# Will this change to a Trainium2 kernel pass its check?

The kernel runs 3 model parts in a row (lintf, moonenc, read2) on the 8 cores of one Trainium2 chip. It is written with Tile and Bass and kept as a source tree under src/, which a build step joins into one file. The check builds it, runs it in the instruction-level simulator with the race detector on, and compares the outputs with a reference. The source before the change passes.

## The change

~~~diff
--- a/src/common/arena.py
+++ b/src/common/arena.py
@@ -13,11 +13,11 @@
     return out
 LINTF_FRONT = rows(
     55296,
-    *((f"x{i}", [128, 1024], BF) for i in range(6)),
+    *((f"x{g}", [128, 2, 1024], BF) for g in range(3)),
     *((f"hn{i}", [128, 1024], BF) for i in range(6)),
     ("hT", [128, 8, 768], BF),
     ("wq", [128, 8, 128], BF), ("wk", [128, 8, 128], BF), ("wv", [128, 8, 128], BF),
-    ("qT", [128, 768], BF), ("kT", [128, 768], BF), ("vaug", [128, 6, 2, 65], BF),
+    ("qz", [128, 2, 768], BF), ("kT", [128, 768], BF), ("vaug", [128, 6, 2, 65], BF),
     ("sT0", [128, 1408], BF), ("sT1", [128, 1408], BF),
     ("elu", [128, 2, 256], F32),
     ("mixn", [128, 6, 128], BF), ("mixT", [128, 768], BF),
@@ -44,7 +44,7 @@
     161792,
     ("m_n", [96, 416], BF), ("m_hT", [104, 4, 96], BF), ("m_hT_all", [104, 4, 768], BF),
     ("m_qk", [128, 6, 2, 52], BF), ("m_rot", [128, 8, 3, 2, 16], F32),
-    ("m_qkT", [52, 2, 768], BF), ("m_vaug", [128, 6, 53], BF), ("m_negm", [128, 6], BF), ("m_inv", [128, 6], F32),
+    ("m_qkT", [128, 2, 768], BF), ("m_vaug", [128, 6, 53], BF), ("m_negm", [128, 6], BF), ("m_inv", [128, 6], F32),
     ("r_gm", [128, 576], BF), ("r_go", [128, 576], BF),
 )
 MOON_LATE = rows(
--- a/src/common/consts.py
+++ b/src/common/consts.py
@@ -11,9 +11,10 @@
         p.affine_select(ident[:], ident[:], [[-1, 128]], ALU.not_equal, 1.0, base=0, channel_multiplier=1).then_inc(s, 1)
         p.affine_select(mask[:, 0:3:2, :], mask[:, 0:3:2, :], [[0, 2], [1, 128]], ALU.is_ge, 0.0, base=0, channel_multiplier=-1).then_inc(s, 1)
 def moon(e):
-    s = e.sem("const")
-    with e.tc.tile_critical(name="ones", done={(s, 2): [e.sb("m_vaug")[:], e.sb("m_h2T")[:]]}):
-        e.pool.memset(e.sb("m_vaug")[:, :, 52:53], 1.0).then_inc(s, 1)
-        e.pool.wait_ge(s, 1)
-        e.pool.memset(e.sb("m_h2T")[96:105, :, :], 1.0).then_inc(s, 1)
+    s, p = e.sem("const"), e.pool
+    with e.tc.tile_critical(name="ones", done={(s, 3): [e.sb("m_vaug")[:], e.sb("m_h2T")[:], e.sb("m_qkT")[:]]}):
+        p.memset(e.sb("m_vaug")[:, :, 52:53], 1.0).then_inc(s, 1)
+        p.memset(e.sb("m_qkT")[:], 0.0).then_inc(s, 1)
+        p.wait_ge(s, 2)
+        p.memset(e.sb("m_h2T")[96:105, :, :], 1.0).then_inc(s, 1)
 
--- a/src/common/exchange.py
+++ b/src/common/exchange.py
@@ -4,7 +4,7 @@
 def gather(cc, out, src, pattern, slot=0):
     n = cc.remote_dma_broadcast_einops(out, src, remote_sem=cc.sems[slot], repeat=pattern)
     cc.wait_inc(cc.sems[slot], n, acquire=[out])
-def scatter(cc, out, src, pattern, slot=0):
+def scatter(cc, out, src, pattern, slot=0, block=False):
     n = cc.remote_dma_broadcast_einops(out, src, remote_sem=cc.sems[slot], rearrange=pattern)
-    cc.wait_inc(cc.sems[slot], n, acquire=[out])
+    cc.wait_inc(cc.sems[slot], n, acquire=[out], block_collective=block)
 
--- a/src/common/pipe.py
+++ b/src/common/pipe.py
@@ -1,7 +1,13 @@
-def accumulate(pe, out, pairs):
+def accumulate(pe, out, pairs, begun=None):
     pairs = list(pairs)
     for k, (lhsT, rhs) in enumerate(pairs):
         last = pe.matmul(out, lhsT, rhs, start=k == 0, stop=k == len(pairs) - 1)
+        if k == 0 and begun is not None:
+            last.then_inc(begun, 1)
+    return last
+def keep_warm(pe, out, ident, rhs, n):
+    for _ in range(n):
+        last = pe.matmul(out, ident, rhs, start=True, stop=True)
     return last
 def transposes(pe, blocks, ident):
     for out, src in blocks:
--- a/src/lintf/attend.py
+++ b/src/lintf/attend.py
@@ -4,20 +4,20 @@
 from src.lintf import config as C
 ALU = mybir.AluOpType
 def scores(e, g):
-    pe, qT, kT = e.pe, e.sb("qT"), e.sb("kT")
-    pe.wait_ge(e.sem("in_qk"), 2 * g + 2)
+    pe, qz, kT = e.pe, e.sb("qz"), e.sb("kT")
+    pe.wait_ge(e.sem("in_qk"), g + 1)
     for h in (0, 1):
-        e64 = slice(64 * h, 64 * h + 64)
         sT = e.sb(f"sT{h}")
         for p in range(g + 1):
             u = g * (g + 1) + h * (g + 1) + p
             ps, left = e.bank(6 + u % 2, [128, 512], F32), e.sem(f"in_s{u % 2}")
-            pe.wait_ge(left, u // 2)
+            if u > 1:
+                pe.wait_ge(left, u // 2)
             for r in (0, 1):
                 first = r if p == g else 0
                 at = (256 * r) if p < g or r == 0 else 256
                 keys, tok = slice(256 * p + 128 * r, 256 * p + 128 * r + 128), slice(256 * g + 128 * first, 256 * g + 256)
-                last = pe.matmul(ps[:, at : at + 256 - 128 * first], kT[e64, keys], qT[e64, tok], start=True, stop=True)
+                last = pe.matmul(ps[:, at : at + 256 - 128 * first], kT[:, keys], qz[:, h, tok], start=True, stop=True)
             last.then_inc(e.sem("in_s_ps"), 1)
             if p < g:
                 e.act.wait_ge(e.sem("in_s_ps"), u + 1)
--- a/src/lintf/front.py
+++ b/src/lintf/front.py
@@ -3,19 +3,19 @@
 def section(e):
     s, sb = e.sem, e.sb
     done = {
-        (s("in_vec"), 2): [sb(n)[:] for n in ("ga", "ba", "gm", "bm", "bq", "bk", "bup", "vec2")],
+        (s("in_vec"), 3): [sb(n)[:] for n in ("ga", "ba", "gm", "bm", "bq", "bk", "bup", "vec2")],
         (s("in_ln"), 12): [sb("in_st")[:]],
         (s("in_rstd"), 12): [sb("power")[:]],
-        (s("in_hn"), 6): [sb("in_mv")[:], *(sb(f"x{i}")[:] for i in range(6))],
+        (s("in_hn"), 6): [sb("in_mv")[:], *(sb(f"x{g}")[:] for g in range(3))],
         (s("in_tp"), 3): [sb(f"hn{i}")[:] for i in range(6)],
         (s("in_hT_v"), 2): [e.pairs[0][:], sb("vec")[:]], (s("in_hT_a"), 3): [e.pairs[0][:], sb("vec")[:]],
         (s("in_qk_ps"), 3): [sb("wq")[:], sb("wk")[:]],
         (s("in_v_ps"), 3): [sb("hT")[:], sb("wv")[:]],
         (s("in_xb"), 1): [sb("x_own")[:], sb("row")[:], sb("xb")[:]],
         (s("in_elu"), 6): [sb("vec")[:]],
-        (s("in_qk"), 6): [sb("elu")[:], sb("vec")[:], e.pairs[2][:]],
+        (s("in_qk"), 3): [sb("elu")[:], sb("vec")[:], e.pairs[2][:]],
         (s("in_v"), 3): [sb("bv")[:], e.pairs[2][:]],
-        (s("in_s_ps"), 12): [sb("qT")[:], sb("kT")[:]],
+        (s("in_s_ps"), 12): [sb("qz")[:], sb("kT")[:]],
         (s("in_s0"), 6): [e.pairs[3][:], sb("mask3")[:]], (s("in_s1"), 6): [e.pairs[3][:], sb("mask3")[:]],
         (s("in_mix"), 3): [sb("sT0")[:], sb("sT1")[:], sb("vaug")[:]],
         (s("in_mixn"), 9): [sb("den")[:]],
@@ -24,7 +24,9 @@
     }
     with e.tc.tile_critical(name="lintf_front", done=done):
         e.pool.memset(sb("vaug")[:, :, :, 64:65], 1.0).then_inc(s("in_one"), 1)
-        e.pe.wait_ge(s("in_one"), 1)
+        e.pool.memset(sb("qz")[:], 0.0).then_inc(s("in_one"), 1)
+        for eng in (e.pe, e.dve):
+            eng.wait_ge(s("in_one"), 2)
         norm_in.stats(e, 0)
         norm_in.stats(e, 1)
         norm_in.vectors(e, 0)
@@ -34,6 +36,7 @@
         norm_in.normalize(e, 4)
         norm_in.normalize(e, 5)
         norm_in.vectors(e, 1)
+        norm_in.vectors(e, 2)
         project.prepare(e)
         norm_in.flip(e, 0)
         norm_in.evacuate(e, 0)
--- a/src/lintf/norm_in.py
+++ b/src/lintf/norm_in.py
@@ -2,21 +2,22 @@
 from src.common.arena import BF
 from src.lintf import config as C
 def vectors(e, part):
-    p, vec = e.pool, e.sb("vec" if part == 0 else "vec2")
-    for name, at in ((("ga", C.GA), ("ba", C.BA)), (("gm", C.GM), ("bm", C.BM), ("bup", C.BUP)))[part]:
-        last = p.tensor_copy(vec[:, at : at + e.sb(name).shape[1]], e.sb(name)[:])
-    if part == 0:
+    p, vec, vec2 = e.pool, e.sb("vec"), e.sb("vec2")
+    if part == 1:
         for k, name in enumerate(("bq", "bk")):
             p.tensor_scalar_add(vec[:, C.BQ1 + k : C.BQ1 + k + 1], e.sb(name)[:], 1.0)
             last = p.tensor_scalar_mul(vec[:, C.NBQ + k : C.NBQ + k + 1], e.sb(name)[:], -1.0)
+    else:
+        for name, out, at in ((("ga", vec, C.GA), ("ba", vec, C.BA)), (("gm", vec2, C.GM), ("bm", vec2, C.BM), ("bup", vec2, C.BUP)))[part // 2]:
+            last = p.tensor_copy(out[:, at : at + e.sb(name).shape[1]], e.sb(name)[:])
     last.then_inc(e.sem("in_vec"), 1)
 def stats(e, i):
-    norms.moments(e.dve, e.sb(f"x{i}")[:], e.sb("in_st")[:, i], e.sb("in_mv")[:, i], e.sem("in_ln"), 2 * i)
+    norms.moments(e.dve, e.sb(f"x{i // 2}")[:, i % 2, :], e.sb("in_st")[:, i], e.sb("in_mv")[:, i], e.sem("in_ln"), 2 * i)
     e.pool.wait_ge(e.sem("in_ln"), 2 * i + 2)
     norms.rstd(e.pool, e.sb("in_mv")[:, i], C.EPS, e.sb("power")[:], e.sem("in_rstd"), 2 * i)
 def normalize(e, i):
     e.dve.wait_ge(e.sem("in_rstd"), 2 * i + 2)
-    norms.normalize(e.dve, e.sb(f"hn{i}")[:], e.sb(f"x{i}")[:], e.sb("in_mv")[:, i]).then_inc(e.sem("in_hn"), 1)
+    norms.normalize(e.dve, e.sb(f"hn{i}")[:], e.sb(f"x{i // 2}")[:, i % 2, :], e.sb("in_mv")[:, i]).then_inc(e.sem("in_hn"), 1)
 def flip(e, g):
     pe, ident, bank = e.pe, e.sb("ident"), 2 * (g % 2)
     halves = [e.bank(bank + b, [128, 4, 256], BF) for b in (0, 1)]
@@ -40,7 +41,8 @@
         src, fn = e.bank(bank + b, [128, 4, 256], BF), evac.affine_v if on_dve else evac.affine_a
         for c in range(4):
             k = 4 * b + c
-            last = fn(e.dve if on_dve else e.act, hT[:, k, 256 * g : 256 * g + 256], src[:, c, :], vec[:, C.GA + k : C.GA + k + 1], vec[:, C.BA + k : C.BA + k + 1])
+            out = hT[:, k, 256 * g : 256 * g + 256].rearrange("f (p k) -> f k p", k=2)
+            last = fn(e.dve if on_dve else e.act, out, src[:, c, :].rearrange("f (k p) -> f k p", k=2), vec[:, C.GA + k : C.GA + k + 1], vec[:, C.BA + k : C.BA + k + 1])
         if on_dve or b == 1:
             last.then_inc(e.sem("in_hT_v" if on_dve else "in_hT_a"), 1)
 
--- a/src/lintf/plan.py
+++ b/src/lintf/plan.py
@@ -11,10 +11,9 @@
 def _bcast(ap, n):
     return ap[:].unsqueeze(0).to_broadcast([n, ap.shape[0]])
 def first(ins):
-    x = ins["lintf_x"][:, :].rearrange("(n p) f -> n p f", p=128)
-    x = [(f"x{n}", x[n]) for n in range(6)]
-    wq, wk, wv = ((f"w{n}", _rows(ins[f"lintf_w_{n}"])) for n in "qkv")
-    return [x[0], x[1], x[2], x[3], wq, wk, x[4], wv, x[5]]
+    x = ins["lintf_x"][:, :].rearrange("(g p k) f -> g p k f", p=128, k=2)
+    x = [(f"x{g}", x[g]) for g in range(3)]
+    return [x[0], x[1], *((f"w{n}", _rows(ins[f"lintf_w_{n}"])) for n in "qkv"), x[2]]
 def vectors(ins):
     i = {k[6:]: v for k, v in ins.items() if k.startswith("lintf_")}
     return [("ga", _vec(i["g_a"])), ("ba", _vec(i["b_a"])), ("bq", _vec(i["b_q"])), ("bk", _vec(i["b_k"])), ("bv", _bcast(i["b_v"], 128))]
--- a/src/lintf/project.py
+++ b/src/lintf/project.py
@@ -10,7 +10,7 @@
     v, res, xb, st = e.dve, e.sb("res"), e.sb("xb"), e.sb("o_st")
     for n in (0, 1):
         cols, ps = slice(512 * n, 512 * n + 512), e.bank(n, [96, 512])
-        pipe.accumulate(e.pe, ps, [(e.sb("mix_r")[:, r, :], e.sb("w_o")[:, r, cols]) for r in range(8)]).then_inc(e.sem("o_ps"), 1)
+        pipe.accumulate(e.pe, ps, [(e.sb("mix_r")[:, r, :], e.sb("w_o")[:, r, cols]) for r in range(8)], None if n else e.sem("o_go")).then_inc(e.sem("o_ps"), 1)
         v.wait_ge(e.sem("o_ps"), n + 1)
         v.tensor_tensor(res[:, cols], ps, xb[:, cols], ALU.add).then_inc(e.sem("o_ln"), 1)
         v.wait_ge(e.sem("o_ln"), n + 1)
@@ -48,11 +48,12 @@
         (s("o_hT0"), 1): [sb("h2T")[:], e.pairs[1][:], sb("vec2")[:]],
         (s("o_hT1"), 1): [sb("h2T")[:], e.pairs[1][:], sb("vec2")[:]],
         (s("o_xb"), 1): [sb("xb")[:], sb("row")[:], sb("res")[:]],
+        (s("o_go"), 1): [],
         (s("o_spare"), 1): [sb("spare")[:], sb("power")[:]],
     }
     with exchange.meet(e, [sb("h2T_all")]) as cc:
         with e.tc.tile_critical(name="lintf_project", done=done):
-            e.sp.wait_ge(s("o_ps"), 1)
+            e.sp.wait_ge(s("o_go"), 1)
             last = stream.feed(e, done, loads, n)
             project(e)
             norm(e)
--- a/src/lintf/qkv.py
+++ b/src/lintf/qkv.py
@@ -9,12 +9,13 @@
     qk, v = e.bank(4, [128, 2, 256], F32), e.bank(5, [128, 2, 128], F32)
     if g:
         pe.wait_ge(e.sem("in_hT_v"), g)
+        pe.wait_ge(e.sem("in_qk"), g)
     pe.wait_ge(e.sem("in_hT_a"), g + 1)
-    pe.wait_ge(e.sem("in_qk"), 2 * g)
     for n, w in enumerate(("wq", "wk")):
         last = pipe.accumulate(pe, qk[:, n, :], [(e.sb(w)[:, c, :], hT[:, c, tok]) for c in range(C.KC)])
     last.then_inc(e.sem("in_qk_ps"), 1)
-    pe.wait_ge(e.sem("in_v"), g)
+    if g:
+        pe.wait_ge(e.sem("in_v"), g)
     for t in (0, 1):
         rows = slice(256 * g + 128 * t, 256 * g + 128 * t + 128)
         last = pipe.accumulate(pe, v[:, t, :], [(hT[:, c, rows], e.sb("wv")[:, c, :]) for c in range(C.KC)])
@@ -22,7 +23,10 @@
 def soften(e, g):
     a, vec, elu, qk = e.act, e.sb("vec"), e.sb("elu"), e.bank(4, [128, 2, 256], F32)
     a.wait_ge(e.sem("in_qk_ps"), g + 1)
-    a.wait_ge(e.sem("in_qk"), 2 * g)
+    if g:
+        a.wait_ge(e.sem("in_qk"), g)
+    else:
+        a.wait_ge(e.sem("in_vec"), 2)
     for n in (0, 1):
         last = a.activation(elu[:, n, :], qk[:, n, :], ACTF.Relu, bias=vec[:, C.NBQ + n : C.NBQ + n + 1], scale=-1.0)
     last.then_inc(e.sem("in_elu"), 1)
@@ -32,9 +36,12 @@
     v, vec, elu, tok = e.dve, e.sb("vec"), e.sb("elu"), slice(256 * g, 256 * g + 256)
     qk, ps_v = e.bank(4, [128, 2, 256], F32), e.bank(5, [128, 2, 2, 64], F32)
     v.wait_ge(e.sem("in_v_ps"), g + 1)
+    if g == 0:
+        v.wait_ge(e.sem("in_vec"), 2)
     bias = e.sb("bv")[:].rearrange("p (h d) -> p h d", h=2).unsqueeze(1).to_broadcast([128, 2, 2, 64])
     v.tensor_tensor(e.sb("vaug")[:, 2 * g : 2 * g + 2, :, 0:64], ps_v, bias, ALU.add).then_inc(e.sem("in_v"), 1)
     v.wait_ge(e.sem("in_elu"), 2 * g + 2)
-    for n, out in enumerate(("qT", "kT")):
-        v.scalar_tensor_tensor(e.sb(out)[:, tok], qk[:, n, :], vec[:, C.BQ1 + n : C.BQ1 + n + 1], elu[:, n, :], ALU.add, ALU.max).then_inc(e.sem("in_qk"), 1)
+    for n, rows, out in ((0, slice(0, 64), e.sb("qz")[0:64, 0, tok]), (0, slice(64, 128), e.sb("qz")[64:128, 1, tok]), (1, slice(0, 128), e.sb("kT")[:, tok])):
+        last = v.scalar_tensor_tensor(out, qk[rows, n, :], vec[rows, C.BQ1 + n : C.BQ1 + n + 1], elu[rows, n, :], ALU.add, ALU.max)
+    last.then_inc(e.sem("in_qk"), 1)
 
--- a/src/moonenc/handover.py
+++ b/src/moonenc/handover.py
@@ -3,7 +3,7 @@
 from src.lintf import fold
 from src.moonenc import layer, norm
 from src.read2 import table
-def run(e, y0_all, units):
+def run(e, units):
     s, sb = e.sem, e.sb
     done = {
         (s("f_ln"), 7): [sb("m_st")[:], sb("m_mv")[:], sb("m_n")[:], sb("m_ga")[:], e.pairs[1][:], sb("m_hT")[:]],
@@ -20,6 +20,4 @@
             evac.table(e, mybir.ActivationFunctionType.Exp).then_inc(s("f_spare"), 1)
             table.flips(e, done, *units, banks=[4, 5, 6, 7])
         layer.gather_features(cc, e)
-    with exchange.meet(e, [y0_all]) as cc:
-        exchange.gather(cc, y0_all[:, :], sb("y0")[:], "R p c -> S (R p) c")
 
--- a/src/moonenc/layer.py
+++ b/src/moonenc/layer.py
@@ -42,7 +42,7 @@
             evac.table(e, ACTF.Gelu_apprx_tanh).then_inc(s("a_spare"), 1)
             if units[1]:
                 table.flips(e, done, *units, banks=[0, 1])
-        exchange.scatter(cc, sb("m_mix_r")[:], sb("m_mixT")[:], "R p (S t) -> S p R t")
+        exchange.scatter(cc, sb("m_mix_r")[:], sb("m_mixT")[:], "R p (S t) -> S p R t", block=True)
     return n
 def block(e, layer, x, loads, n, units):
     s, sb, last = e.sem, e.sb, layer == C.LAYERS - 1
@@ -51,7 +51,7 @@
     chain = 8 if last else 15
     done = {
         (s("b_o"), 1): [sb("m_mix_r")[:], sb("mw_o")[:]],
-        (s("b_ln"), chain): [x[:], sb("m_st")[:], sb("m_mv")[:], sb("m_n")[:], sb("m_gm")[:], e.pairs[0][:]],
+        (s("b_ln"), chain): [x[:], sb("m_st")[:], sb("m_mv")[:], sb("m_n")[:], sb("m_gm")[:], e.pairs[0][:], sb("ident")[:]],
         (s("b_xb"), 1): [sb("m_bdown")[:]],
         (s("b_up"), 3): [sb("mw_up")[:], sb("m_h2T")[:]],
         (s("b_hid"), 3): [e.pairs[1][:], e.pairs[2][:]],
--- a/src/moonenc/qkv.py
+++ b/src/moonenc/qkv.py
@@ -30,7 +30,7 @@
     e.pe.wait_ge(e.sem("a_rot"), 2 * b + 2)
     blocks = [(ps[:, n, 128 * t : 128 * t + 128], e.sb("m_qk")[:, 3 * b + t, n, :]) for n in (0, 1) for t in range(3)]
     pipe.transposes(e.pe, blocks, e.sb("ident")[:]).then_inc(e.sem("a_qk_tp"), 1)
-    out, eng = e.sb("m_qkT")[:, :, 384 * b : 384 * b + 384], e.dve if b else e.act
+    out, eng = e.sb("m_qkT")[0:52, :, 384 * b : 384 * b + 384], e.dve if b else e.act
     eng.wait_ge(e.sem("a_qk_tp"), b + 1)
     (eng.tensor_copy(out, ps) if b else eng.copy(out, ps)).then_inc(e.sem(f"a_qkT{b}"), 1)
 
--- a/src/read2/readout.py
+++ b/src/read2/readout.py
@@ -83,11 +83,11 @@
         (s("s_acc"), 3 * n): [sb("r_acc")[:], sb("r_l")[:], sb("r_al")[:], sb("r_s")[:], sb("r_send")[:], sb("r_ml")[:], e.pairs[3][:]],
     }
     with e.tc.tile_critical(name="read_out", done=done):
-        for g in (0, 1):
-            logits(e, g)
-            weights(e, g)
-            if g == 0:
-                turn(e, 0)
+        logits(e, 0)
+        weights(e, 0)
+        logits(e, 1)
+        turn(e, 0)
+        weights(e, 1)
         for g in range(n):
             if g + 2 < n:
                 logits(e, g + 2)
--- a/src/schedule.py
+++ b/src/schedule.py
@@ -1,5 +1,5 @@
 from concourse import bass, mybir
-from src.common import arena, consts, stream
+from src.common import arena, consts, exchange, stream
 from src.common.env import Env
 from src.lintf import front, mlp, plan as lintf, project
 from src.moonenc import handover, layer, plan as moonenc
@@ -19,9 +19,11 @@
         front.run(e)
         n = project.run(e, [*lintf.late(ins), *table[4:8]], n, (0, 8))
         n = mlp.run(e, [*moonenc.up(ins, 0), *moonenc.bias(ins), *table[8:10]], [*moonenc.attention(ins, 0), *moonenc.down(ins, 0)], n, (8, 7))
-        handover.run(e, y0_all, (15, 5))
+        handover.run(e, (15, 5))
         consts.moon(e)
         n = layer.attention(e, [*table[10:12], *read2.down(ins)[1:]], n, (20, 4))
+        with exchange.meet(e, [y0_all]) as cc:
+            exchange.gather(cc, y0_all[:, :], e.sb("y0")[:], "R p c -> S (R p) c")
         n = layer.block(e, 0, e.sb("y0"), moonenc.attention(ins, 1), n, (24, 6))
         n = layer.attention(e, [*moonenc.up(ins, 1), *moonenc.down(ins, 1), *read2.gate(ins), *read2.down(ins)[:1], *read2.gains(ins)], n, (30, 0))
         n = layer.block(e, 1, e.sb("m_x"), [], n, (30, 0))
~~~

## Review

The diff raises the count of in_vec from 2 to 3, splits vectors into three parts, halves the count of in_qk and replaces qT by a zero-padded qz. This look, following those names from the diff, asks where in src/ in_vec, in_qk, in_one, qT and m_qkT are set, waited on or read.

~~~text
$ grep -rnE 'in_vec|"in_qk"|in_one|"qT"|m_qkT|"const"|o_go|vectors\(' src
src/schedule.py:14:        n = stream.section(e, lintf.vectors(ins), n, "load_vectors", e.act)
src/common/arena.py:20:    ("qT", [128, 768], BF), ("kT", [128, 768], BF), ("vaug", [128, 6, 2, 65], BF),
src/common/arena.py:47:    ("m_qkT", [52, 2, 768], BF), ("m_vaug", [128, 6, 53], BF), ("m_negm", [128, 6], BF), ("m_inv", [128, 6], F32),
src/common/consts.py:4:    ident, mask, s = e.sb("ident"), e.sb("mask3"), e.sem("const")
src/common/consts.py:14:    s = e.sem("const")
src/common/sems.py:17:    "pool0": "in_vec o_xb",
src/moonenc/layer.py:14:        (s("a_sT"), tiles): [sb("m_qkT")[:], sb("m_negm")[:]],
src/moonenc/attend.py:7:    qkT, ps = e.sb("m_qkT"), e.bank(0, [128, 768])
src/moonenc/attend.py:19:    pe, qkT, ident = e.pe, e.sb("m_qkT"), e.sb("ident")
src/moonenc/qkv.py:33:    out, eng = e.sb("m_qkT")[:, :, 384 * b : 384 * b + 384], e.dve if b else e.act
src/lintf/norm_in.py:4:def vectors(e, part):
src/lintf/norm_in.py:12:    last.then_inc(e.sem("in_vec"), 1)
src/lintf/norm_in.py:37:            eng.wait_ge(e.sem("in_vec"), 1)
src/lintf/front.py:6:        (s("in_vec"), 2): [sb(n)[:] for n in ("ga", "ba", "gm", "bm", "bq", "bk", "bup", "vec2")],
src/lintf/front.py:16:        (s("in_qk"), 6): [sb("elu")[:], sb("vec")[:], e.pairs[2][:]],
src/lintf/front.py:18:        (s("in_s_ps"), 12): [sb("qT")[:], sb("kT")[:]],
src/lintf/front.py:26:        e.pool.memset(sb("vaug")[:, :, :, 64:65], 1.0).then_inc(s("in_one"), 1)
src/lintf/front.py:27:        e.pe.wait_ge(s("in_one"), 1)
src/lintf/front.py:30:        norm_in.vectors(e, 0)
src/lintf/front.py:36:        norm_in.vectors(e, 1)
src/lintf/plan.py:18:def vectors(ins):
src/lintf/attend.py:7:    pe, qT, kT = e.pe, e.sb("qT"), e.sb("kT")
src/lintf/attend.py:8:    pe.wait_ge(e.sem("in_qk"), 2 * g + 2)
src/lintf/qkv.py:13:    pe.wait_ge(e.sem("in_qk"), 2 * g)
src/lintf/qkv.py:25:    a.wait_ge(e.sem("in_qk"), 2 * g)
src/lintf/qkv.py:38:    for n, out in enumerate(("qT", "kT")):
src/lintf/qkv.py:39:        v.scalar_tensor_tensor(e.sb(out)[:, tok], qk[:, n, :], vec[:, C.BQ1 + n : C.BQ1 + n + 1], elu[:, n, :], ALU.add, ALU.max).then_inc(e.sem("in_qk"), 1)
~~~

The look listed the lines that match the pattern: evacuate waits in_vec at 1 (norm_in.py:37), const is taken in consts.py, and sems.py:17 groups in_vec with o_xb under one name; no o_go exists in src/ and the diff leaves sems.py alone. Following sems.py:17, this look asks how names share a semaphore, and which one o_go would get.

~~~text
$ cat -n src/common/sems.py | sed -n '1,70p'
1	SHARED = {
2	    "pe0": "in_tp o_ps m_up f_ps a_qkv b_o d_ps s_l e_ps",
3	    "pe1": "in_qk_ps o_tp m_dn a_qk_tp b_up s_t",
4	    "pe2": "in_v_ps a_s b_dn s_o",
5	    "pe3": "in_s_ps a_sT",
6	    "pe4": "in_mix a_mix",
7	    "pe5": "in_mix_tp a_mix_tp",
8	    "dve0": "in_ln o_hn f_y a_rot b_y d_y s_m e_dg",
9	    "dve1": "in_hT_v o_hT0 m_y0 a_qkT1 s_acc e_out1",
10	    "dve2": "in_qk a_max",
11	    "dve3": "in_mixn a_mixn",
12	    "dve4": "in_hn",
13	    "act0": "in_hT_a o_hT1 m_gelu a_qkT0 b_hid s_p e_out0",
14	    "act1": "in_elu m_y1 a_p s_al",
15	    "act2": "in_mixT a_mixT s_pT",
16	    "act3": "o_spare f_spare a_spare b_spare",
17	    "pool0": "in_vec o_xb",
18	    "pool1": "in_xb b_xb",
19	    "pool2": "in_rstd",
20	    "chain0": "o_ln f_ln b_ln g_n d_n e_c",
21	    "chain1": "g_h d_t",
22	}
23	OF = {name: shared for shared, names in SHARED.items() for name in names.split()}
~~~

The table answers it in part: o_go, in_one, const, in_s0 and in_s1 are in no group, so what they get is set where OF is used. in_vec shares pool0 with o_xb, in_qk shares dve2 with a_max. This look, from Env imported by schedule.py in the diff, asks how sem() and bank() resolve names.

~~~text
$ cat -n src/common/env.py | sed -n '1,60p'
1	from src.common import arena, sems
2	class Env:
3	    def __init__(self, tc, ins, outs):
4	        self.tc, self.nc, self.ins, self.outs = tc, tc.nc, ins, outs
5	        nc = tc.nc
6	        self.pe, self.act, self.dve, self.pool, self.sp = nc.tensor, nc.scalar, nc.vector, nc.gpsimd, nc.sync
7	        self.base, self.placed, self.sems = nc.sbuf_base + 31 & ~31, {}, {}
8	        self.pairs = arena.psum(nc)
9	    def sb(self, name):
10	        if name not in self.placed:
11	            offset, shape, dtype = arena.PLAN[name]
12	            self.placed[name] = self.nc.alloc_sbuf_tensor_at(name, shape, dtype, offset=self.base + offset)
13	        return self.placed[name]
14	    def sem(self, name):
15	        name = sems.OF.get(name, name)
16	        if name not in self.sems:
17	            self.sems[name] = self.tc.alloc_semaphore(name)
18	        return self.sems[name]
19	    def bank(self, k, shape, dtype=arena.F32):
20	        pair = self.pairs[k // 2][:] if dtype is arena.F32 else self.pairs[k // 2][:].bitcast(dtype)
21	        n = 1
22	        for d in shape[1:]:
23	            n *= d
24	        flat = pair.rearrange("p b f -> p (b f)")
25	        start = (k % 2) * (flat.shape[1] // 2)
26	        ap = flat[: shape[0], start : start + n]
27	        if len(shape) == 2:
28	            return ap
29	        names = "abcd"[: len(shape) - 1]
30	        return ap.rearrange(f"p ({' '.join(names)}) -> p {' '.join(names)}", **dict(zip(names, shape[1:])))
~~~

sem() gives an ungrouped name its own semaphore through alloc_semaphore (env.py:14-18), so o_go gets a new one; resets between sections are not shown there and stay open. sb() places tiles by PLAN offsets. Following PLAN and the arena hunk, this look asks whether the 1536 bytes qz adds push front tiles onto tiles placed at fixed offsets that live at the same time.

~~~text
$ cat -n src/common/arena.py | sed -n '1,80p'
1	from concourse import mybir
2	BF, F32 = mybir.dt.bfloat16, mybir.dt.float32
3	SIZE = 212480
4	def rows(at, *specs):
5	    out = {}
6	    for name, shape, dtype in specs:
7	        n = 2 if dtype is BF else 4
8	        for d in shape[1:]:
9	            n *= d
10	        out[name] = (at, shape, dtype)
11	        at += n + 31 & ~31
12	    out["end"] = (at, None, None)
13	    return out
14	LINTF_FRONT = rows(
15	    55296,
16	    *((f"x{i}", [128, 1024], BF) for i in range(6)),
17	    *((f"hn{i}", [128, 1024], BF) for i in range(6)),
18	    ("hT", [128, 8, 768], BF),
19	    ("wq", [128, 8, 128], BF), ("wk", [128, 8, 128], BF), ("wv", [128, 8, 128], BF),
20	    ("qT", [128, 768], BF), ("kT", [128, 768], BF), ("vaug", [128, 6, 2, 65], BF),
21	    ("sT0", [128, 1408], BF), ("sT1", [128, 1408], BF),
22	    ("elu", [128, 2, 256], F32),
23	    ("mixn", [128, 6, 128], BF), ("mixT", [128, 768], BF),
24	    ("in_st", [128, 6, 2, 6], F32), ("in_mv", [128, 6, 2], F32), ("den", [128, 4], F32),
25	)
26	LINTF_MID = rows(
27	    116736,
28	    ("w_o", [128, 8, 1024], BF),
29	    ("w_mup", [128, 8, 512], BF), ("w_mdown", [128, 4, 1024], BF),
30	    ("h2T_all", [128, 8, 8, 96], BF), ("hidT", [128, 4, 768], BF),
31	    ("yT0", [128, 8, 4, 96], BF), ("yT1", [128, 8, 4, 96], BF),
32	    ("yr0", [128, 8, 4, 96], BF), ("yr1", [128, 8, 4, 96], BF),
33	    ("mix_r", [128, 8, 96], BF),
34	    ("x_own", [96, 1024], BF), ("row", [96, 1024], BF), ("xb", [96, 1024], F32), ("res", [96, 1024], F32),
35	    ("h2n", [96, 1024], BF), ("h2T", [128, 8, 96], BF),
36	)
37	LINTF_OUT = rows(LINTF_MID["h2n"][0], ("y0", [96, 1024], BF))
38	MOON_W = {
39	    **rows(116736, ("mw_up", [128, 4, 1664], BF), ("m_bdown", [96, 2, 416], BF)),
40	    **rows(133120, ("mw_o", [52, 8, 416], BF)),
41	    **rows(149504, ("mw_down", [128, 13, 416], BF), ("mw_qkv", [104, 4, 3, 52], BF)),
42	}
43	MOON = rows(
44	    161792,
45	    ("m_n", [96, 416], BF), ("m_hT", [104, 4, 96], BF), ("m_hT_all", [104, 4, 768], BF),
46	    ("m_qk", [128, 6, 2, 52], BF), ("m_rot", [128, 8, 3, 2, 16], F32),
47	    ("m_qkT", [52, 2, 768], BF), ("m_vaug", [128, 6, 53], BF), ("m_negm", [128, 6], BF), ("m_inv", [128, 6], F32),
48	    ("r_gm", [128, 576], BF), ("r_go", [128, 576], BF),
49	)
50	MOON_LATE = rows(
51	    180224,
52	    *((f"m_pT{k}", [128, 768], BF) for k in range(3)),
53	    ("m_mixn", [128, 6, 52], BF), ("m_mixT", [52, 768], BF), ("m_mix_r", [52, 8, 96], BF),
54	    ("m_hid", [128, 13, 96], BF), ("m_h2T", [128, 4, 96], BF),
55	)
56	MOON_X = rows(192512, ("m_x", [96, 416], F32), ("m_xb", [96, 416], F32))
57	MOON_OUT = rows(161792 + 832 + 768, ("y1_all", [96, 8, 416], BF), ("m_y", [96, 416], BF))
58	TABLE = {
59	    **rows(0, *((f"tab{k}", [128, 4, 576], BF) for k in range(12))),
60	    **rows(55296, *((f"tabT{k}", [128, 5, 512], BF) for k in range(12))),
61	}
62	READ_W = {
63	    **rows(139776, ("r_wd1", [96, 8, 576], BF)),
64	    **rows(196096, ("r_wd0", [96, 8, 576], BF), ("r_gu", [96, 6, 2, 192], BF)),
65	}
66	READ = {
67	    **rows(
68	        170880,
69	        ("r_x", [128, 576], BF), ("r_h", [128, 576], BF), ("r_hT6", [96, 6, 128], BF), ("r_a", [128, 192], F32),
70	        ("r_hid", [128, 192], BF), ("r_hidT", [96, 2, 128], BF), ("r_ss", [128, 2], F32),
71	    ),
72	    **rows(
73	        116736,
74	        *((f"r_p{k}", [128, 1024], BF) for k in range(2)), *((f"r_pT{k}", [128, 8, 128], BF) for k in range(2)),
75	        ("r_acc", [128, 576], F32), ("r_h2", [128, 576], BF), ("r_hT", [128, 5, 128], BF),
76	    ),
77	    **rows(149504, ("r_o", [128, 8, 576], BF), ("r_send", [128, 576], BF)),
78	    **rows(
79	        180224,
80	        ("r_hidT_all", [96, 8, 2, 128], BF), *((f"r_dg{k}", [128, 128], BF) for k in range(8)), ("r_out", [128, 576], BF),
~~~

Front tiles placed after qz move by 1536 bytes: 55296+36864+6144+3072+1536+1568+5632+2048+3072+288+64+32=115616, below LINTF_MID at 116736, so the sum closes that hazard. Open: in_vec part order, o_go feed, in_qk counts, block_collective, y0 gather, turn order, m_qkT rows. Following the in_vec wait at norm_in.py:37, this look asks which engines wait it, and in which group.

~~~text
$ cat -n src/lintf/norm_in.py | sed -n '1,50p'
1	from src.common import evac, norms, pipe
2	from src.common.arena import BF
3	from src.lintf import config as C
4	def vectors(e, part):
5	    p, vec = e.pool, e.sb("vec" if part == 0 else "vec2")
6	    for name, at in ((("ga", C.GA), ("ba", C.BA)), (("gm", C.GM), ("bm", C.BM), ("bup", C.BUP)))[part]:
7	        last = p.tensor_copy(vec[:, at : at + e.sb(name).shape[1]], e.sb(name)[:])
8	    if part == 0:
9	        for k, name in enumerate(("bq", "bk")):
10	            p.tensor_scalar_add(vec[:, C.BQ1 + k : C.BQ1 + k + 1], e.sb(name)[:], 1.0)
11	            last = p.tensor_scalar_mul(vec[:, C.NBQ + k : C.NBQ + k + 1], e.sb(name)[:], -1.0)
12	    last.then_inc(e.sem("in_vec"), 1)
13	def stats(e, i):
14	    norms.moments(e.dve, e.sb(f"x{i}")[:], e.sb("in_st")[:, i], e.sb("in_mv")[:, i], e.sem("in_ln"), 2 * i)
15	    e.pool.wait_ge(e.sem("in_ln"), 2 * i + 2)
16	    norms.rstd(e.pool, e.sb("in_mv")[:, i], C.EPS, e.sb("power")[:], e.sem("in_rstd"), 2 * i)
17	def normalize(e, i):
18	    e.dve.wait_ge(e.sem("in_rstd"), 2 * i + 2)
19	    norms.normalize(e.dve, e.sb(f"hn{i}")[:], e.sb(f"x{i}")[:], e.sb("in_mv")[:, i]).then_inc(e.sem("in_hn"), 1)
20	def flip(e, g):
21	    pe, ident, bank = e.pe, e.sb("ident"), 2 * (g % 2)
22	    halves = [e.bank(bank + b, [128, 4, 256], BF) for b in (0, 1)]
23	    if g == 2:
24	        pe.wait_ge(e.sem("in_hT_a"), 1)
25	    for t in (0, 1):
26	        i = 2 * g + t
27	        pe.wait_ge(e.sem("in_hn"), i + 1)
28	        src = e.sb(f"hn{i}")
29	        for b in (0, 1):
30	            last = pipe.transposes(pe, [(halves[b][:, c, 128 * t : 128 * t + 128], src[:, 4 * b + c :: 8]) for c in range(4)], ident[:])
31	    last.then_inc(e.sem("in_tp"), 1)
32	def evacuate(e, g):
33	    vec, hT, bank = e.sb("vec"), e.sb("hT"), 2 * (g % 2)
34	    for eng in (e.dve, e.act):
35	        eng.wait_ge(e.sem("in_tp"), g + 1)
36	        if g == 0:
37	            eng.wait_ge(e.sem("in_vec"), 1)
38	    for b in (0, 1):
39	        on_dve = b == 0 and g > 0
40	        src, fn = e.bank(bank + b, [128, 4, 256], BF), evac.affine_v if on_dve else evac.affine_a
41	        for c in range(4):
42	            k = 4 * b + c
43	            last = fn(e.dve if on_dve else e.act, hT[:, k, 256 * g : 256 * g + 256], src[:, c, :], vec[:, C.GA + k : C.GA + k + 1], vec[:, C.BA + k : C.BA + k + 1])
44	        if on_dve or b == 1:
45	            last.then_inc(e.sem("in_hT_v" if on_dve else "in_hT_a"), 1)
~~~

Both engines wait in_vec at 1 for group 0 (norm_in.py:34-37), and the new part 0 still writes the GA and BA columns used in lines 41-43, so that wait covers them. BQ and BK move to count 2. Following the schedule.py hunk, this look asks where the y0 gather lands among loads and exchanges, and whether shortening first() from nine loads to six breaks the running count n.

~~~text
$ cat -n src/schedule.py | sed -n '1,60p'
1	from concourse import bass, mybir
2	from src.common import arena, consts, stream
3	from src.common.env import Env
4	from src.lintf import front, mlp, plan as lintf, project
5	from src.moonenc import handover, layer, plan as moonenc
6	from src.read2 import plan as read2, run as read2_run
7	def run(tc, ins, outs):
8	    e = Env(tc, ins, outs)
9	    nc, table = tc.nc, read2.table(ins)
10	    y0_all = nc.dram_tensor("y0_all", [768, 1024], arena.BF)
11	    with nc.sbuf_tensor("arena", [128, arena.SIZE], mybir.dt.uint8), tc.manual_schedule():
12	        consts.build(e)
13	        n = stream.section(e, lintf.first(ins), 0, "load_first")
14	        n = stream.section(e, lintf.vectors(ins), n, "load_vectors", e.act)
15	        own = nc.sync.partition_id() * 96
16	        nc.sync.dma_start(e.sb("x_own")[:], ins["lintf_x"][bass.ds(own, 96), :])
17	        n = stream.section(e, [*lintf.middle(ins), *moonenc.small(ins)], n, "load_middle")
18	        n = stream.section(e, table[:4], n, "load_table")
19	        front.run(e)
20	        n = project.run(e, [*lintf.late(ins), *table[4:8]], n, (0, 8))
21	        n = mlp.run(e, [*moonenc.up(ins, 0), *moonenc.bias(ins), *table[8:10]], [*moonenc.attention(ins, 0), *moonenc.down(ins, 0)], n, (8, 7))
22	        handover.run(e, y0_all, (15, 5))
23	        consts.moon(e)
24	        n = layer.attention(e, [*table[10:12], *read2.down(ins)[1:]], n, (20, 4))
25	        n = layer.block(e, 0, e.sb("y0"), moonenc.attention(ins, 1), n, (24, 6))
26	        n = layer.attention(e, [*moonenc.up(ins, 1), *moonenc.down(ins, 1), *read2.gate(ins), *read2.down(ins)[:1], *read2.gains(ins)], n, (30, 0))
27	        n = layer.block(e, 1, e.sb("m_x"), [], n, (30, 0))
28	        read2_run.before(e)
29	        nc.sync.dma_start(outs[0][:, :], y0_all[:, :])
30	        nc.sync.dma_start(outs[1][:, :].rearrange("(r p) f -> p r f", p=96), e.sb("y1_all")[:])
31	        read2_run.after(e)
32	        nc.sync.dma_start(outs[2][:, :], e.sb("r_out")[:])
~~~

Following stream.feed from the diff, this look asks how stream.py counts its loads and uses semaphores, since first() now yields six loads, and the feed in project.py waits o_go instead of o_ps.

~~~text
$ grep -rnE . src/common/stream.py
1:RING = 16
2:def feed(e, done, loads, first, queue=None):
3:    for k, (name, src, *view) in enumerate(loads, first):
4:        sem, dst = e.sem(f"ring{k % RING}"), e.sb(name)
5:        assert (sem, 16) not in done, f"{name}: more than {RING} loads in a section"
6:        done[(sem, 16)] = [dst[:]]
7:        (queue or e.sp).dma_start(view[0](dst) if view else dst[:], src).then_inc(sem, 16)
8:    return first + len(loads)
9:def section(e, loads, first, label, queue=None):
10:    done = {}
11:    with e.tc.tile_critical(name=label, done=done):
12:        return feed(e, done, loads, first, queue)
~~~

stream.py:3-7 gives each load ring k mod 16, so dropping three loads shifts later rings equally and keeps their distances; an empty done list for o_go is not explained. In schedule.py the y0 gather moves from line 22 to after line 24. Following scatter's new argument in exchange.py, this look asks where lib/concourse handles block_collective and defines wait_inc.

~~~text
$ grep -rnE 'block_collective|def wait_inc|def tile_collective|def tile_critical|def collective|def remote_dma_broadcast_einops' lib/concourse
(library or docs, not printed)
~~~

The search pointed to tile.py lines 607-806 and open_sends.py line 656 for block_collective, and to tile.py line 727 for wait_inc. Reading tile.py there, this look asks what a wait on a slot does without block_collective, and what the executed Pool wait holds back.

~~~text
$ cat -n lib/concourse/tile.py | sed -n '732,808p'
(library or docs, not printed)
~~~

The docstring at tile.py:737-782 says that a wait on a slot (not a kept semaphore) without block_collective does not itself execute, and that with it the wait runs on Pool and holds back later sends of its own collective, so that the group deadlocks if one of those is among the counted ones, or if a peer depends on one before it can send what is counted. Following m_qkT and the exchange calls from the diff, this look asks which rows of m_qkT attend.py reads, which collectives stand around the moved y0 gather, and whether an empty done list occurs already.

~~~text
$ grep -rnE 'qkT|def meet|collective\(|exchange\.[a-z]+\(|: \[\],|keep_warm|e\.sb\("y0"\)|entry|def (gather|scatter|gather_features)|x\[:|partition_broadcast' src
src/schedule.py:25:        n = layer.block(e, 0, e.sb("y0"), moonenc.attention(ins, 1), n, (24, 6))
src/common/arena.py:47:    ("m_qkT", [52, 2, 768], BF), ("m_vaug", [128, 6, 53], BF), ("m_negm", [128, 6], BF), ("m_inv", [128, 6], F32),
src/common/exchange.py:2:def meet(e, outs, sems=1, ins=()):
src/common/exchange.py:3:    return e.tc.collective(replica_groups=ALL, shared_outs=[o[:] for o in outs], shared_ins=list(ins), sems=sems)
src/common/exchange.py:4:def gather(cc, out, src, pattern, slot=0):
src/common/exchange.py:7:def scatter(cc, out, src, pattern, slot=0):
src/common/sems.py:9:    "dve1": "in_hT_v o_hT0 m_y0 a_qkT1 s_acc e_out1",
src/common/sems.py:13:    "act0": "in_hT_a o_hT1 m_gelu a_qkT0 b_hid s_p e_out0",
src/common/norms.py:7:        last = v.bn_stats(st[:, k, :], x[:, k * w : (k + 1) * w])
src/moonenc/handover.py:14:    with exchange.meet(e, [sb("m_hT_all")]) as cc:
src/moonenc/handover.py:23:    with exchange.meet(e, [y0_all]) as cc:
src/moonenc/handover.py:24:        exchange.gather(cc, y0_all[:, :], sb("y0")[:], "R p c -> S (R p) c")
src/moonenc/layer.py:12:        (s("a_qkT0"), 1): [], (s("a_qkT1"), 1): [], (s("a_s"), tiles): [],
src/moonenc/layer.py:14:        (s("a_sT"), tiles): [sb("m_qkT")[:], sb("m_negm")[:]],
src/moonenc/layer.py:22:    with exchange.meet(e, [sb("m_mix_r")]) as cc:
src/moonenc/layer.py:45:        exchange.scatter(cc, sb("m_mix_r")[:], sb("m_mixT")[:], "R p (S t) -> S p R t")
src/moonenc/layer.py:54:        (s("b_ln"), chain): [x[:], sb("m_st")[:], sb("m_mv")[:], sb("m_n")[:], sb("m_gm")[:], e.pairs[0][:]],
src/moonenc/layer.py:64:    with exchange.meet(e, [got]) as cc:
src/moonenc/layer.py:68:            mlp.project(e, x[:, 0:416])
src/moonenc/layer.py:79:            exchange.gather(cc, got[:], out[:], "R p f -> S p R f")
src/moonenc/layer.py:83:def gather_features(cc, e):
src/moonenc/layer.py:84:    exchange.gather(cc, e.sb("m_hT_all")[:].rearrange("p c (r t) -> p c r t", r=8), e.sb("m_hT")[:], "R p c t -> S p c R t")
src/moonenc/attend.py:7:    qkT, ps = e.sb("m_qkT"), e.bank(0, [128, 768])
src/moonenc/attend.py:8:    q = qkT[:, 0, 128 * j : 128 * j + 128]
src/moonenc/attend.py:11:            e.pe.wait_ge(e.sem(f"a_qkT{b}"), 1)
src/moonenc/attend.py:14:    e.pe.matmul(ps[:, 0:512], q, qkT[:, 1, 0:512], start=True, stop=True)
src/moonenc/attend.py:15:    e.pe.matmul(ps[:, 512:768], q, qkT[:, 1, 512:768], start=True, stop=True).then_inc(e.sem("a_s"), 1)
src/moonenc/attend.py:19:    pe, qkT, ident = e.pe, e.sb("m_qkT"), e.sb("ident")
src/moonenc/attend.py:21:    q, negm = qkT[:, 0, 128 * j : 128 * j + 128], e.sb("m_negm")[:, j : j + 1].to_broadcast([128, 128])
src/moonenc/attend.py:28:            last = pe.matmul(pair[:, i, :], qkT[:, 1, 128 * i : 128 * i + 128], q, start=False, stop=i == hi - 1)
src/moonenc/qkv.py:33:    out, eng = e.sb("m_qkT")[:, :, 384 * b : 384 * b + 384], e.dve if b else e.act
src/moonenc/qkv.py:35:    (eng.tensor_copy(out, ps) if b else eng.copy(out, ps)).then_inc(e.sem(f"a_qkT{b}"), 1)
src/read2/readout.py:45:def gather(e, g):
src/read2/run.py:5:    with exchange.meet(e, [sb("r_hidT_all")]) as cc:
src/read2/run.py:7:        exchange.gather(cc, sb("r_hidT_all")[:], sb("r_hidT")[:], "R p m t -> S p R m t")
src/read2/run.py:11:    with exchange.meet(e, [sb("r_o"), sb("r_mls")], sems=2) as cc:
src/read2/run.py:13:        exchange.gather(cc, sb("r_mls")[:], sb("r_ml")[:], "R p k -> S p R k", slot=1)
src/read2/run.py:14:        exchange.gather(cc, sb("r_o")[:], sb("r_send")[:], "R p f -> S p R f")
src/lintf/mlp.py:40:    with exchange.meet(e, [sb("yr0"), sb("yr1")], sems=2) as cc:
src/lintf/mlp.py:50:            exchange.scatter(cc, sb(f"yr{k}")[:], sb(f"yT{k}")[:], "R p S c t -> S p R c t", slot=k)
(45 lines in all)
~~~

Done entries with empty lists stand at layer.py:12, so o_go's list is a used form; attend.py:8-28 reads all rows of m_qkT, zeroed on rows 52-127 by consts.moon. The y0 gather now follows the scatter at layer.py:45, and r_gu (205312-209920) later overwrites its source y0 (206336-208384). Following the earlier pointer to open_sends.py line 656, this look asks whether the message there concerns overwriting a send's source.

~~~text
$ cat -n lib/concourse/open_sends.py | sed -n '612,684p'
(library or docs, not printed)
~~~

The message there concerns resets of the descriptor rings under sends counted on a local_sem of their own, which the scatter and gather shown in the diff do not use, so it did not show the rule for overwriting a source; y0 and m_qkT over yT0/yT1 stay open. Following the readout.py hunk, this look asks whether logits(1) ahead of turn(0) and weights(1) after it breaks a count or bank order.

~~~text
$ cat -n src/read2/readout.py | sed -n '1,80p'
1	from concourse import mybir
2	from src.common import pipe
3	from src.common.arena import BF
4	from src.read2 import config as C
5	ALU, ACTF, AX = mybir.AluOpType, mybir.ActivationFunctionType, mybir.AxisListType
6	LAST = C.GROUPS - 1
7	def _max(e, g):
8	    return e.sb("r_ml")[:, 0:1] if g == LAST else e.sb("r_m")[:, g : g + 1]
9	def logits(e, g):
10	    if g > 1:
11	        e.pe.wait_ge(e.sem("s_p"), g - 1)
12	    for n in (0, 1):
13	        ps, tabT, hT = e.bank(2 * (g % 2) + n, [128, 512]), e.sb(f"tabT{2 * g + n}"), e.sb("r_hT")
14	        rows = [128, 128, 128, 128, 64]
15	        last = pipe.accumulate(e.pe, ps, [(hT[:k, c, :], tabT[:k, c, :]) for c, k in enumerate(rows)])
16	    last.then_inc(e.sem("s_l"), 1)
17	def weights(e, g):
18	    v, a, s, m, nm = e.dve, e.act, e.sem("s_m"), _max(e, g), e.sb("r_nm")[:, g : g + 1]
19	    ps, own = e.bank(2 * (g % 2), [128, 1024]), e.sb("r_fin")[:, 0:1]
20	    v.wait_ge(e.sem("s_l"), g + 1)
21	    v.tensor_reduce(own if g else m, ps, AX.X, ALU.max).then_inc(s, 1)
22	    v.wait_ge(s, 3 * g + 1)
23	    if g:
24	        v.tensor_tensor(m, own, _max(e, g - 1), ALU.max).then_inc(s, 1)
25	    else:
26	        v.tensor_copy(e.sb("r_fin")[:, 1:2], m).then_inc(s, 1)
27	    v.wait_ge(s, 3 * g + 2)
28	    v.tensor_scalar_mul(nm, m, -1.0).then_inc(s, 1)
29	    a.wait_ge(s, 3 * g + 3)
30	    if g > 1:
31	        a.wait_ge(e.sem("s_t"), g - 1)
32	    a.activation(e.sb(f"r_p{g % 2}")[:], ps, ACTF.Exp, bias=nm, accum_out=e.sb("r_s")[:, g : g + 1]).then_inc(e.sem("s_p"), 1)
33	    if g:
34	        a.activation(e.sb("r_al")[:, g : g + 1], _max(e, g - 1), ACTF.Exp, bias=nm).then_inc(e.sem("s_al"), 1)
35	def turn(e, g):
36	    ps, p = e.bank(4 + g % 2, [128, 8, 128], BF), e.sb(f"r_p{g % 2}")
37	    e.pe.wait_ge(e.sem("s_p"), g + 1)
38	    if g > 1:
39	        e.pe.wait_ge(e.sem("s_pT"), g - 1)
40	    pipe.transposes(e.pe, [(ps[:, b, :], p[:, 128 * b : 128 * b + 128]) for b in range(8)], e.sb("ident")[:]).then_inc(e.sem("s_t"), 1)
41	    e.act.wait_ge(e.sem("s_t"), g + 1)
42	    if g > 1:
43	        e.act.wait_ge(e.sem("s_o"), g - 1)
44	    e.act.copy(e.sb(f"r_pT{g % 2}")[:], ps).then_inc(e.sem("s_pT"), 1)
45	def gather(e, g):
46	    e.pe.wait_ge(e.sem("s_pT"), g + 1)
47	    if g:
48	        e.pe.wait_ge(e.sem("s_acc"), 3 * g)
49	    halves = [e.bank(6 + n, [128, C.HALF]) for n in (0, 1)]
50	    for b in range(8):
51	        for n in (0, 1):
52	            rows = e.sb(f"tab{2 * g + b // 4}")[:, b % 4, C.HALF * n : C.HALF * n + C.HALF]
53	            last = e.pe.matmul(halves[n], e.sb(f"r_pT{g % 2}")[:, b, :], rows, start=b == 0, stop=b == 7)
54	    last.then_inc(e.sem("s_o"), 1)
55	def add(e, g):
56	    v, acc, l, s = e.dve, e.sb("r_acc"), e.sb("r_l"), e.sem("s_acc")
57	    out = e.sb("r_send") if g == LAST else acc
58	    total = e.sb("r_ml")[:, 1:2] if g == LAST else l[:, g : g + 1]
59	    v.wait_ge(e.sem("s_o"), g + 1)
60	    if g:
61	        v.wait_ge(e.sem("s_al"), g)
62	        v.wait_ge(s, 3 * g)
63	    for n in (0, 1):
64	        ps, cols = e.bank(6 + n, [128, C.HALF]), slice(C.HALF * n, C.HALF * n + C.HALF)
65	        if g:
66	            v.scalar_tensor_tensor(out[:, cols], acc[:, cols], e.sb("r_al")[:, g : g + 1], ps, ALU.mult, ALU.add).then_inc(s, 1)
67	        else:
68	            v.tensor_copy(out[:, cols], ps).then_inc(s, 1)
69	    if g:
70	        v.scalar_tensor_tensor(total, l[:, g - 1 : g], e.sb("r_al")[:, g : g + 1], e.sb("r_s")[:, g : g + 1], ALU.mult, ALU.add).then_inc(s, 1)
71	    else:
72	        v.tensor_copy(total, e.sb("r_s")[:, 0:1]).then_inc(s, 1)
73	def section(e):
74	    s, sb, n = e.sem, e.sb, C.GROUPS
75	    done = {
76	        (s("s_l"), n): [sb("r_hT")[:], *(sb(f"tabT{k}")[:] for k in range(12))],
77	        (s("s_m"), 3 * n): [sb("r_m")[:], sb("r_fin")[:]],
78	        (s("s_p"), n): [e.pairs[0][:], e.pairs[1][:], sb("r_nm")[:], sb("r_s")[:]],
79	        (s("s_al"), n - 1): [sb("r_m")[:], sb("r_nm")[:], sb("r_al")[:]],
80	        (s("s_t"), n): [sb("r_p0")[:], sb("r_p1")[:], sb("ident")[:]],
~~~

readout.py:9-44 answers the order: logits(1) writes banks 2 and 3, reads nothing of turn(0), waits only for g above 1, and the orders on ACT and DVE stay as before. Still open: reuse of y0 after its send, and the m_qkT memset over yT0 and yT1.

## Verdict

1. The change pads qz and m_qkT with zeros, pairs token rows per partition, splits vectors in three, merges in_qk counts, moves the y0 gather and starts the project.py loads earlier.
2. Memory: front tiles now end at 115616, below 116736 (arena.py:14-27). Closed.
3. BQ1/NBQ move from in_vec 1 to 2. ACT waits 2 before its group 0 Relu, DVE before its group 0 activation; GA/BA keep wait 1 (norm_in.py:34-43). Pool needs nothing later, so no cycle. Closed.
4. in_qk counts one per group, after the last of three DVE writes; norm_in.py:41-45 signals the same way. PE, ACT and scores wait g or g+1. PE and DVE wait in_one 2 for the qz zeros. Closed.
5. Tokens: x row 2p+k goes to tile half k, and the strided evacuation restores natural order. Closed.
6. Ring numbers shift by three equally for all later loads (stream.py:3-7). o_go has its own semaphore (env.py:14-18); an empty list stands at layer.py:12.
7. readout.py:9-44: logits(1) writes banks 2 and 3, reads r_hT, tabT2 and tabT3, and needs nothing of turn(0). Closed.
8. Weightiest, open: r_gu overwrites y0 after its later send, and the m_qkT memset covers parts of yT0 and yT1. m_vaug already covered part of yT1, and collectives lie between in both cases, so Tile likely orders them. The blocking wait stands last in its collective, so it holds no send it counts (tile.py:769-773).

Forecast: passes.

## The check

~~~text
tile_stack_lintf_moonenc_read2.py: 37 modules, 1251 lines
Relative error of output 0 in the simulator: 3.109e-03
Relative error of output 1 in the simulator: 3.564e-03
Relative error of output 2 in the simulator: 8.972e-03
1 passed
~~~

## What the pass rests on

The check passed, with errors from 3.109e-03 to 8.972e-03, so it reported none of the hazards left open; the run does not show why. A candidate is the new wait of in_vec at 2 on ACT, which guards NBQ in qkv.py. Following in_vec to front.py, this look asks whether another order of Pool and ACT there would cover that read.

~~~text
$ cat -n src/lintf/front.py | sed -n '24,75p'
24	    }
25	    with e.tc.tile_critical(name="lintf_front", done=done):
26	        e.pool.memset(sb("vaug")[:, :, :, 64:65], 1.0).then_inc(s("in_one"), 1)
27	        e.pool.memset(sb("qz")[:], 0.0).then_inc(s("in_one"), 1)
28	        for eng in (e.pe, e.dve):
29	            eng.wait_ge(s("in_one"), 2)
30	        norm_in.stats(e, 0)
31	        norm_in.stats(e, 1)
32	        norm_in.vectors(e, 0)
33	        for i in range(2, 6):
34	            norm_in.normalize(e, i - 2)
35	            norm_in.stats(e, i)
36	        norm_in.normalize(e, 4)
37	        norm_in.normalize(e, 5)
38	        norm_in.vectors(e, 1)
39	        norm_in.vectors(e, 2)
40	        project.prepare(e)
41	        norm_in.flip(e, 0)
42	        norm_in.evacuate(e, 0)
43	        norm_in.flip(e, 1)
44	        norm_in.evacuate(e, 1)
45	        qkv.project(e, 0)
46	        qkv.soften(e, 0)
47	        qkv.activate(e, 0)
48	        norm_in.flip(e, 2)
49	        norm_in.evacuate(e, 2)
50	        qkv.project(e, 1)
51	        qkv.soften(e, 1)
52	        attend.scores(e, 0)
53	        qkv.activate(e, 1)
54	        qkv.project(e, 2)
55	        qkv.soften(e, 2)
56	        attend.mix(e, 0)
57	        attend.scores(e, 1)
58	        qkv.activate(e, 2)
59	        attend.mix(e, 1)
60	        attend.scores(e, 2)
61	        attend.mix(e, 2)
62	def run(e):
63	    with exchange.meet(e, [e.sb("mix_r")]) as cc:
64	        section(e)
65	        exchange.scatter(cc, e.sb("mix_r")[:], e.sb("mixT")[:], "R p (S t) -> S p R t")
~~~

The candidate wait stands in soften, with a second one on DVE in the same file. Following the diff's hunk of qkv.py, this look asks for the exact lines of both waits in the changed file, and whether anything ahead of the first Relu on ACT waits for a Pool instruction behind vectors(1).

~~~text
$ cat -n src/lintf/qkv.py | sed -n '1,48p'
1	from concourse import mybir
2	from src.common import pipe
3	from src.common.arena import F32
4	from src.lintf import config as C
5	ALU, ACTF = mybir.AluOpType, mybir.ActivationFunctionType
6	def project(e, g):
7	    pe, hT = e.pe, e.sb("hT")
8	    tok = slice(256 * g, 256 * g + 256)
9	    qk, v = e.bank(4, [128, 2, 256], F32), e.bank(5, [128, 2, 128], F32)
10	    if g:
11	        pe.wait_ge(e.sem("in_hT_v"), g)
12	        pe.wait_ge(e.sem("in_qk"), g)
13	    pe.wait_ge(e.sem("in_hT_a"), g + 1)
14	    for n, w in enumerate(("wq", "wk")):
15	        last = pipe.accumulate(pe, qk[:, n, :], [(e.sb(w)[:, c, :], hT[:, c, tok]) for c in range(C.KC)])
16	    last.then_inc(e.sem("in_qk_ps"), 1)
17	    if g:
18	        pe.wait_ge(e.sem("in_v"), g)
19	    for t in (0, 1):
20	        rows = slice(256 * g + 128 * t, 256 * g + 128 * t + 128)
21	        last = pipe.accumulate(pe, v[:, t, :], [(hT[:, c, rows], e.sb("wv")[:, c, :]) for c in range(C.KC)])
22	    last.then_inc(e.sem("in_v_ps"), 1)
23	def soften(e, g):
24	    a, vec, elu, qk = e.act, e.sb("vec"), e.sb("elu"), e.bank(4, [128, 2, 256], F32)
25	    a.wait_ge(e.sem("in_qk_ps"), g + 1)
26	    if g:
27	        a.wait_ge(e.sem("in_qk"), g)
28	    else:
29	        a.wait_ge(e.sem("in_vec"), 2)
30	    for n in (0, 1):
31	        last = a.activation(elu[:, n, :], qk[:, n, :], ACTF.Relu, bias=vec[:, C.NBQ + n : C.NBQ + n + 1], scale=-1.0)
32	    last.then_inc(e.sem("in_elu"), 1)
33	    a.wait_ge(e.sem("in_elu"), 2 * g + 1)
34	    a.activation(elu[:], elu[:], ACTF.Exp, scale=-1.0).then_inc(e.sem("in_elu"), 1)
35	def activate(e, g):
36	    v, vec, elu, tok = e.dve, e.sb("vec"), e.sb("elu"), slice(256 * g, 256 * g + 256)
37	    qk, ps_v = e.bank(4, [128, 2, 256], F32), e.bank(5, [128, 2, 2, 64], F32)
38	    v.wait_ge(e.sem("in_v_ps"), g + 1)
39	    if g == 0:
40	        v.wait_ge(e.sem("in_vec"), 2)
41	    bias = e.sb("bv")[:].rearrange("p (h d) -> p h d", h=2).unsqueeze(1).to_broadcast([128, 2, 2, 64])
42	    v.tensor_tensor(e.sb("vaug")[:, 2 * g : 2 * g + 2, :, 0:64], ps_v, bias, ALU.add).then_inc(e.sem("in_v"), 1)
43	    v.wait_ge(e.sem("in_elu"), 2 * g + 2)
44	    for n, rows, out in ((0, slice(0, 64), e.sb("qz")[0:64, 0, tok]), (0, slice(64, 128), e.sb("qz")[64:128, 1, tok]), (1, slice(0, 128), e.sb("kT")[:, tok])):
45	        last = v.scalar_tensor_tensor(out, qk[rows, n, :], vec[rows, C.BQ1 + n : C.BQ1 + n + 1], elu[rows, n, :], ALU.add, ALU.max)
46	    last.then_inc(e.sem("in_qk"), 1)
~~~

front.py:32-40 puts vectors(1) on Pool behind stats(5), while ACT reaches soften(0) after evacuate(0) and evacuate(1), which wait at most for in_tp 2 and in_vec 1. Apart from qkv.py:29 itself, no line read ahead of that Relu waits for vectors(1). This patch lowers qkv.py:29 to 1, and asks whether anything else orders NBQ.

The wait at qkv.py:29 (in_vec at 2) makes the Relu on ACT of group 0 wait until Pool has written the NBQ columns of vec in part 1. With 1 it waits only for part 0, GA and BA. ACT then stands behind in_qk_ps 1 and in_tp 2, which come from normalize(3) at the latest, whereas vectors(1) on Pool follows rstd(5). The Pool write and the ACT read of NBQ are then ordered by nothing, so the race detector should find them; the DVE wait at line 40 comes too late to help.

~~~diff
--- a/src/lintf/qkv.py
+++ b/src/lintf/qkv.py
@@ -26,7 +26,7 @@
     if g:
         a.wait_ge(e.sem("in_qk"), g)
     else:
-        a.wait_ge(e.sem("in_vec"), 2)
+        a.wait_ge(e.sem("in_vec"), 1)
     for n in (0, 1):
         last = a.activation(elu[:, n, :], qk[:, n, :], ACTF.Relu, bias=vec[:, C.NBQ + n : C.NBQ + n + 1], scale=-1.0)
     last.then_inc(e.sem("in_elu"), 1)
~~~

The build should succeed and the run should stop in lintf_front with a RaceCondition on vec between a Pool write of vectors(1) and the ACT Relu of group 0; less likely, a read of uninitialized bytes in NBQ is reported first.

~~~text
tile_stack_lintf_moonenc_read2.py: 37 modules, 1251 lines
E   concourse.bass_interp.WorkerRaceCondition: Worker process crashed during simulation: 1 (exit code 1), 2 (exit code 1), 3 (exit code 1), 4 (exit code 1), 5 (exit code 1), 6 (exit code 1), 7 (exit code 1), 8 (exit code 1)
E   Worker 1 raised bass_rust.RaceCondition: Single-core race (core 0)
E   READ(timed_kernel/vec_213) without proper synchronization with prior op WRITE(timed_kernel/vec_213) which is Pool instruction #29, but this READ is only synchronized with Pool instructions through #23.
E   Prior Instruction I-294 :  PL TensorScalarPtr out=[dt.float32@timed_kernel/vec_213_set+18:[[20, 128], [1, 1]]] in=[dt.bfloat16@timed_kernel/bq_136_set:[[1, 128], [1, 1]], -1] op0=AluOpType.mult reverse0=False op1=AluOpType.bypass reverse1=False apply_transpose=False is_tensor_scalar_addr=False is_scalar_tensor_tensor=False is_tensor_tensor_scan=False negate_second_output=False  layer=timed_kernel
E   Current Instruction I-394 : ACT Activation wait:S[pool0]>=1 out=[dt.float32@timed_kernel/elu_216_set:[[512, 128], [1, 256]]] in=[dt.float32@pair2_set:[[1024, 128], [1, 256]], dt.float32@timed_kernel/vec_213_set+18:[[20, 128], [1, 1]], -1, 0] func=ActivationFunctionType.Relu  layer=timed_kernel
E   Prior WRITE AP: PhysicalAccessPattern(ap=[[20, 128], [1, 1]], offset=18, dtype=dt.float32, dynamic_ap_info=None, memref='timed_kernel/vec_213', memsetref='timed_kernel/vec_213_set', shape_register=None, bass_ap=None)
E   Current READ AP: PhysicalAccessPattern(ap=[[20, 128], [1, 1]], offset=18, dtype=dt.float32, dynamic_ap_info=None, memref='timed_kernel/vec_213', memsetref='timed_kernel/vec_213_set', shape_register=None, bass_ap=None)
E   Shadow view of prior WRITE:173
E   Shadow view of current READ:173
E   Prior Instruction Traceback:
E     File "test_sim_stack_lintf_moonenc_read2.py", line 1161, in test_tile_stack_lintf_moonenc_read2
E       _rtest()
E     File "test_sim_stack_lintf_moonenc_read2.py", line 867, in test_tile_stack_lintf_moonenc_read2
E       _ret = tile_stack_lintf_moonenc_read2_kernel(tc, ins, outs)
E     File "src/main.py:8, in tile_stack_lintf_moonenc_read2_kernel
E       schedule__run(tc, ins, outs)
E     File "src/schedule.py:19, in schedule__run
E       lintf_front__run(e)
E     File "src/lintf/front.py:64, in lintf_front__run
E       lintf_front__section(e)
E     File "src/lintf/front.py:38, in lintf_front__section
E       lintf_norm_in__vectors(e, 1)
E     File "src/lintf/norm_in.py:9, in lintf_norm_in__vectors
E       last = p.tensor_scalar_mul(vec[:, lintf_config__NBQ + k : lintf_config__NBQ + k + 1], e.sb(name)[:], -1.0)
E   Current Instruction Traceback:
E     File "test_sim_stack_lintf_moonenc_read2.py", line 1161, in test_tile_stack_lintf_moonenc_read2
E       _rtest()
E     File "test_sim_stack_lintf_moonenc_read2.py", line 867, in test_tile_stack_lintf_moonenc_read2
E       _ret = tile_stack_lintf_moonenc_read2_kernel(tc, ins, outs)
E     File "src/main.py:8, in tile_stack_lintf_moonenc_read2_kernel
E       schedule__run(tc, ins, outs)
E     File "src/schedule.py:19, in schedule__run
E       lintf_front__run(e)
E     File "src/lintf/front.py:64, in lintf_front__run
E       lintf_front__section(e)
E     File "src/lintf/front.py:46, in lintf_front__section
E       lintf_qkv__soften(e, 0)
E     File "src/lintf/qkv.py:31, in lintf_qkv__soften
E       last = a.activation(elu[:, n, :], qk[:, n, :], lintf_qkv__ACTF.Relu, bias=vec[:, lintf_config__NBQ + n : lintf_config__NBQ + n + 1], scale=-1.0)
E   caused by RuntimeError: in instruction I-394: OpDebugInfo(OpDebugInfoData { op_name: None, tensorizer_id: None, filename: Some("tile_stack_lintf_moonenc_read2.py"), lineno: Some(490), bass_funcname: Some("lintf_qkv__soften"), kernel_name: Some("test_tile_stack_lintf_moonenc_read2:timed_kernel"), 
E   (The other workers' errors are in this exception's `raised`, and on stderr.)
1 failed
~~~

## Why

The change moves Pool's writes of the BQ1 and NBQ columns of vec into vectors(1), so in_vec signals them at 2 instead of 1. In src/lintf/qkv.py, soften has ACT wait for in_vec 2 before the group 0 Relu that reads NBQ. With that wait lowered to 1, worker 1 raised RaceCondition: the Relu's read of vec was not synchronized with Pool's NBQ write in vectors(1). The runs isolate nothing else of the change, such as the DVE wait in activate, the moved y0 gather or the m_qkT memset; the first run shows only that the check passes with all of them.

In these versions, ACT's read of NBQ held where ACT had waited for the in_vec count that Pool's last NBQ write raised, and failed where ACT had waited only for the count before it.

Read before the verdict: src/common/sems.py:1-70, src/common/env.py:1-60, src/common/arena.py:1-80, src/lintf/norm_in.py:1-50, src/schedule.py:1-60, lib/concourse/tile.py:732-808, lib/concourse/open_sends.py:612-684, src/read2/readout.py:1-80.
